# Will this change to a Trainium2 kernel pass its check?

The kernel runs 3 model parts in a row (glmedge, zamba, falcon3) on the 8 cores of one Trainium2 chip. It is written with Tile and Bass and kept as a source tree under src/, which a build step joins into one file. The check builds it, runs it in the instruction-level simulator with the race detector on, and compares the outputs with a reference. The source before the change passes.

## The change

~~~diff
--- a/src/common/arena.py
+++ b/src/common/arena.py
@@ -53,6 +53,8 @@
         self.turn[self.MAIN] += 1
         at = self.MAIN[(self.turn[self.MAIN] - 1) % len(self.MAIN)]
         return [self.psum.tile([P, 512], F32, name=f"{name}_{n}", offset=(at + n) * BANK) for n in range(2)]
+    def main(self, n, name):
+        return self.psum.tile([P, 512], F32, name=name, offset=n * BANK)
     def wide(self, name):
         return self._banks(name, self.SIDE, 2 * BANK, F32)
     def single(self, name, dtype=F32):
--- a/src/glmedge/plan.py
+++ b/src/glmedge/plan.py
@@ -12,6 +12,7 @@
 V, K_T, Q_T = Place("temp_b", 3840, 256, TILES), Place("temp_b", 4608), Place("temp_b", 5376, 512, 2)
 PROBS, PROBS_T, MIXED = Place("temp_b", 6400, 1536, 2), Place("temp_b", 9472, 1536, 2), Place("temp_b", 12544, 512, TILES)
 SILU, HID, HID_T = Place("temp_a", 0, 768, 2), Place("temp_a", 1536, 768, 2), Place("temp_a", 3072, 1536, 2)
+AT_ONCE = 10
 class Glmedge:
     def __init__(self, k):
         self.k, self.w = k, k.of(NAME)
@@ -54,7 +55,10 @@
         k, w = self.k, self.w
         for tile, piece in self.wo.loads(w["w_o"]):
             k.stream.load(tile, piece)
-        for tile, piece in in_turn(self.gate.loads(w["w_gate"]), self.up.loads(w["w_up"])):
-            k.stream.load(tile, piece, run=2 * HIDDEN)
+        for n, (tile, piece) in enumerate(in_turn(self.gate.loads(w["w_gate"]), self.up.loads(w["w_up"]))):
+            if n < AT_ONCE:
+                k.stream.load(tile, piece, run=2 * HIDDEN)
+            else:
+                k.stream.add("gate and up", tile, piece, run=2 * HIDDEN)
         self.down.add("down", w["w_down"])
 
--- a/src/schedule.py
+++ b/src/schedule.py
@@ -44,6 +44,7 @@
     loom = k.loom
     first, second = Side(mlp.factor(k, g, 0)), Side(mlp.factor(k, g, 1))
     loom.until(lambda: first.done, first, last)
+    k.stream.need("gate and up")
     loom.weave(mlp.gate_up(k, g, 0, (0, 1)), second, last)
     k.read_rank()
     z.load_weights()
@@ -69,6 +70,7 @@
         yield wait
         if i in g.turned:
             break
+    yield 6000 if i else 2000
     yield from inproj.factors(k, z, i)
     yield 1000
     yield from end
@@ -98,13 +100,14 @@
         loom.weave(inproj.project_steps_and_states(k, z, i), *filter(None, [before]), *rest)
         first = Side(chain.decays_and_links(k, z, i))
         k.stream.need("values")
-        loom.weave(inproj.project_values(k, z, i), *filter(None, [before]), first, *rest)
+        loom.weave(inproj.project_values(k, z, i, (0, 1)), *filter(None, [before]), first, *rest)
         if before:
             loom.until(lambda: before.done, before, first, *rest)
             k.stream.need("out")
             loom.weave(out.project_out(k, z, i - 1), first, *rest)
             ends.append(Side(first_output() if i == 1 else zamba_finish.finish(k, z, i - 1, g.x2[i - 1])))
             rest = sides + ends
+        loom.weave(inproj.project_values(k, z, i, (2, 3)), first, *rest)
         before = Side(chain.values_and_mix(k, z, i))
         k.stream.need("gate")
         loom.weave(inproj.project_gate(k, z, i), first, before, *rest)
--- a/src/zamba/finish.py
+++ b/src/zamba/finish.py
@@ -1,12 +1,12 @@
 from src.common.exchange import sums
 from src.common.norms import rstd_of_parts
 from src.common.residual import X3, add_parts
-from src.common.types import ALU, BF16, OWN, P, TILES
+from src.common.types import ALU, BF16, OWN, P
 from src.zamba.config import ALL_CHANNELS, EPS
 def finish(k, z, i, x2):
     nc = k.nc
     yield k.exchange.left(("a", i))
-    total = yield from add_parts(k, k.exchange.a[i][:], on_pe=i == TILES - 1)
+    total = yield from add_parts(k, k.exchange.a[i][:], on_pe=i != 1)
     factor = z.stat(3)
     rstd_of_parts(k, factor[:], sums(k.exchange.a[i][:]), ALL_CHANNELS, EPS)
     x3 = z.x3[i] = k.arena.tile(X3, [P, OWN], BF16, "x3", i)
--- a/src/zamba/inproj.py
+++ b/src/zamba/inproj.py
@@ -23,7 +23,7 @@
     k.nc.vector.tensor_tensor(out, raw, row[:].unsqueeze(1).to_broadcast([P, count, P]), ALU.mult)
 def project_steps_and_states(k, z, i):
     nc = k.nc
-    z.u_bank[i] = k.arena.pair("u")
+    z.u_bank[i] = [k.arena.main(n, f"u{n}") for n in range(2)]
     bank = z.u_bank[i][1]
     z.steps[i] = bank[:, P : P + HEADS]
     for n in range(KT):
@@ -33,17 +33,18 @@
         k.stream.mark = nc.tensor.matmul(bank[:, :P], z.wbc[:, n, :], k.exchange.operand(i, n), start=n == 0, stop=n == KT - 1)
         yield P
     to_tokens(k, z, i, z.row[i], slice(TILES_U - 1, TILES_U))
-def project_values(k, z, i):
+def project_values(k, z, i, tiles):
     bank = z.u_bank[i][0]
-    for m in range(TILES_U - 1):
+    for m in tiles:
         for n in range(KT):
             w = z.wval[n, m * P : m * P + P]
             to = bank[:, m * P : m * P + P]
             k.stream.mark = k.nc.tensor.matmul(to, w, k.exchange.operand(i, n), start=n == 0, stop=n == KT - 1)
             yield P
-    to_tokens(k, z, i, z.row[i], slice(0, TILES_U - 1))
+    if m == TILES_U - 2:
+        to_tokens(k, z, i, z.row[i], slice(0, TILES_U - 1))
 def project_gate(k, z, i):
-    bank, _ = k.arena.pair("z")
+    bank = k.arena.main(2, "z")
     for n in range(KT):
         to = bank[:, :CHANNELS]
         k.stream.mark = k.nc.tensor.matmul(to, k.exchange.operand(i, n), z.wz[n], start=n == 0, stop=n == KT - 1)
--- a/src/zamba/out.py
+++ b/src/zamba/out.py
@@ -16,13 +16,12 @@
     nc.vector.tensor_copy(sums(partial[:]), square[:].unsqueeze(1).to_broadcast([P, CORES, 1]))
 def project_out(k, z, i):
     nc, partial, mix_t = k.nc, z.partial, z.mix_t[i]
-    for half in range(2):
-        for c, (bank, copy) in enumerate(zip(k.arena.pair("zout"), (nc.scalar.copy, nc.vector.tensor_copy))):
-            first = half * 1024 + c * 512
-            for m in range(4):
-                w = z.wo[m, slice(first, first + 512)]
-                k.stream.mark = nc.tensor.matmul(bank[:], mix_t[:, m, :], w, start=m == 0, stop=m == 3)
-                yield 512
-            copy(partial[:, first // OWN : first // OWN + 2, :OWN], bank[:].rearrange("p (s c) -> p s c", s=2))
+    for c in range(4):
+        bank, copy = k.arena.main(2 + c % 2, "zout"), (nc.vector.tensor_copy if c % 2 else nc.scalar.copy)
+        for m in range(4):
+            w = z.wo[m, slice(512 * c, 512 * c + 512)]
+            k.stream.mark = nc.tensor.matmul(bank[:], mix_t[:, m, :], w, start=m == 0, stop=m == 3)
+            yield 512
+        copy(partial[:, 2 * c : 2 * c + 2, :OWN], bank[:].rearrange("p (s c) -> p s c", s=2))
     k.exchange.scatter(("a", i), k.exchange.a[i][:], partial[:])
 
~~~

## Review

The diff adds Arena.main in src/common/arena.py, which places PSUM tiles at a fixed bank number instead of rotating pairs through turn. This look reads the whole arena file: which banks belong to MAIN and SIDE, how pairs rotated before, and which other tiles can lie in banks 0 to 3?

~~~text
$ cat -n src/common/arena.py | sed -n '1,80p'
1	from typing import NamedTuple
2	from concourse.bass import MemoryType
3	from src.common.types import BF16, F32, P
4	REGIONS = {
5	    "gate_up": 49152,
6	    "down": 24576,
7	    "qkv": 16384,
8	    "wo": 8192,
9	    "zin": 37120,
10	    "ring_a": 3 * 4128,
11	    "ring_b": 3 * 4128,
12	    "small_x": 1024,
13	    "const": 4288,
14	    "resid": 6784,
15	    "partial": 2 * 4128,
16	    "temp_a": 9216,
17	    "temp_b": 23072,
18	}
19	BANK = 2048
20	class Place(NamedTuple):
21	    region: str
22	    offset: int
23	    size: int = 0
24	    copies: int = 1
25	    def at(self, i):
26	        return START[self.region] + self.offset + (i % self.copies) * self.size
27	def starts():
28	    at, out = 0, {}
29	    for name, size in REGIONS.items():
30	        assert size % 32 == 0, name
31	        out[name] = at
32	        at += size
33	    return out
34	START = starts()
35	class Arena:
36	    MAIN, SIDE, SINGLE = (0, 2), (4,), (6, 7)
37	    def __init__(self, tc, stack):
38	        self.sbuf = stack.enter_context(tc.sbuf_pool(name="arena", bufs=1))
39	        self.psum = stack.enter_context(tc.psum_pool(name="banks", bufs=1))
40	        self.turn = {self.MAIN: 0, self.SIDE: 0, self.SINGLE: 0}
41	    def tile(self, place, shape, dtype, name, i=0):
42	        width = 4 if dtype == F32 else 2
43	        for n in shape[1:]:
44	            width *= n
45	        end = place.offset + (place.size * place.copies if place.size else width)
46	        assert end <= REGIONS[place.region] and (not place.size or width <= place.size), (name, end, width)
47	        return self.sbuf.tile(list(shape), dtype, name=f"{name}_{i}", offset=place.at(i))
48	    def _banks(self, name, slots, size, dtype):
49	        self.turn[slots] += 1
50	        at = slots[(self.turn[slots] - 1) % len(slots)] * BANK
51	        return self.psum.tile([P, size // (4 if dtype == F32 else 2)], dtype, name=name, offset=at)
52	    def pair(self, name):
53	        self.turn[self.MAIN] += 1
54	        at = self.MAIN[(self.turn[self.MAIN] - 1) % len(self.MAIN)]
55	        return [self.psum.tile([P, 512], F32, name=f"{name}_{n}", offset=(at + n) * BANK) for n in range(2)]
56	    def wide(self, name):
57	        return self._banks(name, self.SIDE, 2 * BANK, F32)
58	    def single(self, name, dtype=F32):
59	        return self._banks(name, self.SINGLE, BANK, dtype)
~~~

Arena.pair alternates banks 0-1 and 2-3; SIDE is banks 4-5 and SINGLE 6 and 7. Arena.main takes fixed banks instead. This grep over src/ asks which places take a pair, a wide or a single, and where u_bank, steps, need, add and project_values are used.

~~~text
$ grep -rnE '\.pair\(|\.wide\(|\.single\(|u_bank|z\.steps|\.need\(|stream\.add\(|\.add\(|project_values|project_gate|project_out\(|\.mark' src
src/schedule.py:57:        k.stream.need("down")
src/schedule.py:97:        k.stream.need("states")
src/schedule.py:100:        k.stream.need("values")
src/schedule.py:101:        loom.weave(inproj.project_values(k, z, i), *filter(None, [before]), first, *rest)
src/schedule.py:104:            k.stream.need("out")
src/schedule.py:105:            loom.weave(out.project_out(k, z, i - 1), first, *rest)
src/schedule.py:109:        k.stream.need("gate")
src/schedule.py:110:        loom.weave(inproj.project_gate(k, z, i), first, before, *rest)
src/schedule.py:113:    loom.weave(out.project_out(k, z, 2), *ends)
src/common/stream.py:12:        self.mark = None
src/common/stream.py:25:        if self.mark:
src/common/stream.py:26:            self.k.tc.add_manual_dep(section, self.mark.ins.name, BEHIND, reason="the stream follows PE")
src/common/stream.py:50:            self.k.stream.add(label, tile, piece)
src/common/vectors.py:37:        bank = k.arena.single("vectors_t", BF16)[:].rearrange("p (n f) -> p n f", n=8)
src/common/vectors.py:41:        bank = k.arena.single("spread")
src/common/residual.py:11:        bank = k.arena.single("parts")
src/common/residual.py:25:    bank = k.arena.single("turned", BF16)[:].rearrange("p (n f) -> p n f", n=8)
src/build.py:29:            out.add(n.name)
src/build.py:36:                out.add(n.id)
src/build.py:38:                out.add(n.name)
src/build.py:90:            top and self.strong.add(home)
src/build.py:96:                top and self.strong.add(home)
src/build.py:176:        seen.add(a)
src/build.py:182:        begun.add(name)
src/zamba/mix.py:9:    bank = k.arena.single("val", BF16)
src/zamba/mix.py:16:    both = k.arena.wide("mix")
src/zamba/link.py:6:    bank = k.arena.single("cross")[:].rearrange("p (j f) -> p j f", j=4)
src/zamba/inproj.py:14:    bank = k.arena.single("factor_row")
src/zamba/inproj.py:21:    raw = z.u_bank[i][tiles.start // (TILES_U - 1)][:, : count * P].rearrange("p (m f) -> p m f", m=count)
src/zamba/inproj.py:26:    z.u_bank[i] = k.arena.pair("u")
src/zamba/inproj.py:27:    bank = z.u_bank[i][1]
src/zamba/inproj.py:28:    z.steps[i] = bank[:, P : P + HEADS]
src/zamba/inproj.py:30:        k.stream.mark = nc.tensor.matmul(z.steps[i], k.exchange.operand(i, n), z.wdt[:, n, :], start=n == 0, stop=n == KT - 1)
src/zamba/inproj.py:33:        k.stream.mark = nc.tensor.matmul(bank[:, :P], z.wbc[:, n, :], k.exchange.operand(i, n), start=n == 0, stop=n == KT - 1)
src/zamba/inproj.py:36:def project_values(k, z, i):
src/zamba/inproj.py:37:    bank = z.u_bank[i][0]
src/zamba/inproj.py:42:            k.stream.mark = k.nc.tensor.matmul(to, w, k.exchange.operand(i, n), start=n == 0, stop=n == KT - 1)
src/zamba/inproj.py:45:def project_gate(k, z, i):
src/zamba/inproj.py:46:    bank, _ = k.arena.pair("z")
src/zamba/inproj.py:49:        k.stream.mark = k.nc.tensor.matmul(to, k.exchange.operand(i, n), z.wz[n], start=n == 0, stop=n == KT - 1)
(88 lines in all)
~~~

The arena lines gave the banks but not the order in which the weaves run. The diff splits project_values around project_out in src/schedule.py, so this look reads that file: in which order are banks 0 to 3 written across steps i, and which sides run beside them?

~~~text
$ cat -n src/schedule.py | sed -n '1,80p'
1	from concourse import mybir
2	from src.common.weave import Side, drain
3	from src.falcon3 import chain as falcon3_chain, keys, rope as falcon3_rope
4	from src.falcon3.plan import Falcon3
5	from src.glmedge import attention, finish as glmedge_finish, mlp, prologue, qkv, wo
6	from src.glmedge.plan import Glmedge
7	from src.zamba import chain, finish as zamba_finish, inproj, out
8	from src.zamba.plan import Zamba
9	ENGINES = {getattr(mybir.EngineType, name) for name in ("PE", "Activation", "DVE", "Pool", "SP")}
10	def loads(k, g, z, f):
11	    g.load_first()
12	    g.load_rest()
13	    for layer in (g, z, f):
14	        layer.load_vectors()
15	def attention_part(k, g):
16	    loom, due = k.loom, k.exchange.due
17	    loom.weave(prologue.first_norm(k, g, 0))
18	    attend = []
19	    for i in range(3):
20	        norm = Side(prologue.first_norm(k, g, i + 1) if i < 2 else iter(()))
21	        loom.weave(qkv.project(k, g, i), norm, *attend)
22	        drain(norm)
23	        if i == 0:
24	            g.load_own()
25	            k.vectors.load()
26	        attend.append(Side(attention.attend(k, g, i)))
27	    loom.until(lambda: attend[1].done, *attend)
28	    loom.reach(due["a", 0], *attend)
29	    k.vectors.turn()
30	    loom.weave(wo.attention_out(k, g, 0), attend[2])
31	    norm = Side(wo.second_norm(k, g, 0))
32	    loom.until(lambda: norm.done, norm, attend[2])
33	    loom.reach(due["a", 1], attend[2])
34	    loom.weave(wo.attention_out(k, g, 1), attend[2])
35	    norm = Side(wo.second_norm(k, g, 1))
36	    loom.until(lambda: norm.done and attend[2].done, norm, attend[2])
37	    def last_tile():
38	        yield k.exchange.left(("a", 2))
39	        yield from wo.attention_out(k, g, 2, side=True)
40	        yield from wo.second_norm(k, g, 2)
41	        yield from mlp.factor(k, g, 2)
42	    return Side(last_tile())
43	def mlp_part(k, g, z, f, last):
44	    loom = k.loom
45	    first, second = Side(mlp.factor(k, g, 0)), Side(mlp.factor(k, g, 1))
46	    loom.until(lambda: first.done, first, last)
47	    loom.weave(mlp.gate_up(k, g, 0, (0, 1)), second, last)
48	    k.read_rank()
49	    z.load_weights()
50	    loom.until(lambda: last.done and second.done, second, last)
51	    z.make_constants()
52	    f.make_constants()
53	    sides, keys_0 = [], Side(keys.turn_keys(k, f, 0), 8000)
54	    for i in range(3):
55	        if i < 2:
56	            loom.weave(mlp.gate_up(k, g, i + 1, (0,)), keys_0, *sides)
57	        k.stream.need("down")
58	        loom.weave(mlp.turn_hidden(k, g, i, 0))
59	        loom.weave(mlp.turn_hidden(k, g, i, 1))
60	        loom.weave(mlp.down(k, g, i), *sides)
61	        sides.append(Side(finished(k, g, z, i), 3000 if i < 2 else 0))
62	        if i < 2:
63	            loom.weave(mlp.gate_up(k, g, i + 1, (1,)), keys_0, *sides)
64	    drain(keys_0)
65	    return sides
66	def finished(k, g, z, i):
67	    end = glmedge_finish.finish(k, g, i)
68	    for wait in end:
69	        yield wait
70	        if i in g.turned:
71	            break
72	    yield from inproj.factors(k, z, i)
73	    yield 1000
74	    yield from end
75	def zamba_part(k, g, z, f, sides):
76	    loom = k.loom
77	    z.start()
78	    turned = Side(keys.turn_keys(k, f, 1))
79	    ends, before = [turned], None
80	    def first_output():
~~~

The grep named the takers in src/zamba and src/common, but its output was cut, so the list is incomplete; the read showed mlp.gate_up, mlp.down and keys.turn_keys in the weave. The rest of src/schedule.py is read next: in which order does zamba_part call projections and sides, and what follows it?

~~~text
$ cat -n src/schedule.py | sed -n '75,150p'
75	def zamba_part(k, g, z, f, sides):
76	    loom = k.loom
77	    z.start()
78	    turned = Side(keys.turn_keys(k, f, 1))
79	    ends, before = [turned], None
80	    def first_output():
81	        end = zamba_finish.finish(k, z, 0, g.x2[0])
82	        for wait in end:
83	            if 0 in z.x3:
84	                break
85	            yield wait
86	        yield 3000
87	        while not turned.done:
88	            yield 500
89	        decode = falcon3_chain.decode(k, f, z.x3[0])
90	        yield next(decode)
91	        yield next(decode)
92	        yield from end
93	        yield from decode
94	    for i in range(3):
95	        loom.until(lambda: i in z.row, *sides, *ends)
96	        rest = sides + ends
97	        k.stream.need("states")
98	        loom.weave(inproj.project_steps_and_states(k, z, i), *filter(None, [before]), *rest)
99	        first = Side(chain.decays_and_links(k, z, i))
100	        k.stream.need("values")
101	        loom.weave(inproj.project_values(k, z, i), *filter(None, [before]), first, *rest)
102	        if before:
103	            loom.until(lambda: before.done, before, first, *rest)
104	            k.stream.need("out")
105	            loom.weave(out.project_out(k, z, i - 1), first, *rest)
106	            ends.append(Side(first_output() if i == 1 else zamba_finish.finish(k, z, i - 1, g.x2[i - 1])))
107	            rest = sides + ends
108	        before = Side(chain.values_and_mix(k, z, i))
109	        k.stream.need("gate")
110	        loom.weave(inproj.project_gate(k, z, i), first, before, *rest)
111	        loom.until(lambda: first.done, first, before, *rest)
112	    loom.until(lambda: before.done, before, *ends)
113	    loom.weave(out.project_out(k, z, 2), *ends)
114	    ends.append(Side(zamba_finish.finish(k, z, 2, g.x2[2])))
115	    loom.until(lambda: all(side.done for side in sides + ends), *sides, *ends)
116	def run(k):
117	    g, z, f = Glmedge(k), Zamba(k), Falcon3(k)
118	    with k.tc.manual_schedule(engines=ENGINES):
119	        loads(k, g, z, f)
120	        sides = mlp_part(k, g, z, f, attention_part(k, g))
121	        f.load_weights()
122	        falcon3_rope.spread_zero(k, f)
123	        zamba_part(k, g, z, f, sides)
~~~

zamba_part runs states, values 0-1, out of i-1, values 2-3, then gate, so bank 0 is held open across project_out with first running beside. src/zamba/inproj.py is read next, from the diff: what do to_tokens, z.steps and project_gate leave in the banks, and what does factors do?

~~~text
$ cat -n src/zamba/inproj.py | sed -n '1,62p'
1	from src.common.exchange import sums
2	from src.common.norms import rstd_of_parts
3	from src.common.types import ALU, BF16, F32, KT, P, WIDTH
4	from src.zamba.config import CHANNELS, EPS, HEADS, TAPS
5	from src.zamba.plan import DIAGONAL, FACTOR_ROW, SILU_Z, TILES_U
6	def factors(k, z, i):
7	    nc = k.nc
8	    factor = z.factor[i] = z.stat(i)
9	    rstd_of_parts(k, factor[:], sums(k.exchange.b[i][:]), WIDTH, EPS)
10	    diagonal = k.arena.tile(DIAGONAL, [P, 2, P], BF16, "diagonal", i)
11	    nc.vector.tensor_scalar_mul(diagonal[:, 0, :], k.consts.ident[:], factor[:])
12	    nc.vector.scalar_tensor_tensor(diagonal[:, 1, :], k.consts.ident[:], factor[:], diagonal[:, 0, :], ALU.mult, ALU.subtract)
13	    yield 1500
14	    bank = k.arena.single("factor_row")
15	    for part in range(2):
16	        nc.tensor.matmul(bank[:, :P], k.consts.ones[:], diagonal[:, part, :], start=part == 0, stop=part == 1)
17	    z.row[i] = k.arena.tile(FACTOR_ROW, [P, P], F32, "factor_row", i)
18	    nc.scalar.copy(z.row[i][:], bank[:, :P])
19	def to_tokens(k, z, i, row, tiles):
20	    count = tiles.stop - tiles.start
21	    raw = z.u_bank[i][tiles.start // (TILES_U - 1)][:, : count * P].rearrange("p (m f) -> p m f", m=count)
22	    out = z.u[:, tiles, TAPS - 1 + i * P : TAPS - 1 + i * P + P]
23	    k.nc.vector.tensor_tensor(out, raw, row[:].unsqueeze(1).to_broadcast([P, count, P]), ALU.mult)
24	def project_steps_and_states(k, z, i):
25	    nc = k.nc
26	    z.u_bank[i] = k.arena.pair("u")
27	    bank = z.u_bank[i][1]
28	    z.steps[i] = bank[:, P : P + HEADS]
29	    for n in range(KT):
30	        k.stream.mark = nc.tensor.matmul(z.steps[i], k.exchange.operand(i, n), z.wdt[:, n, :], start=n == 0, stop=n == KT - 1)
31	        yield 50
32	    for n in range(KT):
33	        k.stream.mark = nc.tensor.matmul(bank[:, :P], z.wbc[:, n, :], k.exchange.operand(i, n), start=n == 0, stop=n == KT - 1)
34	        yield P
35	    to_tokens(k, z, i, z.row[i], slice(TILES_U - 1, TILES_U))
36	def project_values(k, z, i):
37	    bank = z.u_bank[i][0]
38	    for m in range(TILES_U - 1):
39	        for n in range(KT):
40	            w = z.wval[n, m * P : m * P + P]
41	            to = bank[:, m * P : m * P + P]
42	            k.stream.mark = k.nc.tensor.matmul(to, w, k.exchange.operand(i, n), start=n == 0, stop=n == KT - 1)
43	            yield P
44	    to_tokens(k, z, i, z.row[i], slice(0, TILES_U - 1))
45	def project_gate(k, z, i):
46	    bank, _ = k.arena.pair("z")
47	    for n in range(KT):
48	        to = bank[:, :CHANNELS]
49	        k.stream.mark = k.nc.tensor.matmul(to, k.exchange.operand(i, n), z.wz[n], start=n == 0, stop=n == KT - 1)
50	        yield CHANNELS
51	    z.silu_z[i] = k.arena.tile(SILU_Z, [P, CHANNELS], BF16, "silu_z", i)
52	    k.tables.silu(z.silu_z[i][:], bank[:, :CHANNELS], scale=z.factor[i][:])
~~~

The order in zamba_part is known, but not what its chains read. In the changed kernel decays_and_links can start before values 2-3 are written, so src/zamba/chain.py, named by schedule.py lines 99 and 108, is read: what does each chain call?

~~~text
$ cat -n src/zamba/chain.py | sed -n '1,80p'
1	from src.zamba.conv import convolve_states, convolve_values
2	from src.zamba.decay import fades, step_sizes
3	from src.zamba.link import links
4	from src.zamba.mix import mix, values_by_token
5	from src.zamba.out import turn_gated
6	def decays_and_links(k, z, i):
7	    steps = step_sizes(k, z, i)
8	    yield 4500
9	    fades(k, z, i, steps)
10	    yield 1000
11	    convolve_states(k, z, i)
12	    yield 2500
13	    links(k, z, i)
14	def values_and_mix(k, z, i):
15	    yield 1200
16	    convolve_values(k, z, i)
17	    yield 1500
18	    with_dt = values_by_token(k, z, i)
19	    yield 1200
20	    while i not in z.silu_z:
21	        yield 300
22	    mix(k, z, i, with_dt)
23	    yield 2000
24	    turn_gated(k, z, i)
~~~

The first grep over src/ was cut, so pair takers in the other folders are still open. This narrower grep asks for the complete list of lines that take pairs or wides and of the stream labels that are added or needed.

~~~text
$ grep -rnE 'arena\.(pair|wide|main)|\bpair\(|\.add\("|\.need\(|psum\.tile|arena\.psum' src
src/schedule.py:57:        k.stream.need("down")
src/schedule.py:97:        k.stream.need("states")
src/schedule.py:100:        k.stream.need("values")
src/schedule.py:104:            k.stream.need("out")
src/schedule.py:109:        k.stream.need("gate")
src/common/arena.py:51:        return self.psum.tile([P, size // (4 if dtype == F32 else 2)], dtype, name=name, offset=at)
src/common/arena.py:52:    def pair(self, name):
src/common/arena.py:55:        return [self.psum.tile([P, 512], F32, name=f"{name}_{n}", offset=(at + n) * BANK) for n in range(2)]
src/common/vectors.py:18:    def pair(self, name, source):
src/zamba/mix.py:16:    both = k.arena.wide("mix")
src/zamba/inproj.py:26:    z.u_bank[i] = k.arena.pair("u")
src/zamba/inproj.py:46:    bank, _ = k.arena.pair("z")
src/zamba/decay.py:21:    bank = k.arena.wide("exponents")
src/zamba/plan.py:32:        v.pair("g_a_zamba", w["g_a"])
src/zamba/plan.py:76:        self.wz.add("gate", w["w_z"])
src/zamba/plan.py:78:        self.wo.add("out", w["w_o"])
src/zamba/out.py:20:        for c, (bank, copy) in enumerate(zip(k.arena.pair("zout"), (nc.scalar.copy, nc.vector.tensor_copy))):
src/glmedge/mlp.py:15:    banks = [k.arena.pair("gate_up") for _ in halves]
src/glmedge/mlp.py:40:        for c, (bank, copy) in enumerate(zip(k.arena.pair("down"), (nc.scalar.copy, nc.vector.tensor_copy))):
src/glmedge/plan.py:49:        self.k.vectors.pair("g_m", self.w["g_m"])
src/glmedge/plan.py:59:        self.down.add("down", w["w_down"])
src/glmedge/attention.py:10:    scores = k.arena.wide("scores")[:].rearrange("p (h s) -> p h s", h=HEADS)
src/glmedge/wo.py:5:    bank = k.arena.wide("wo") if side else k.arena.pair("wo")[0]
src/glmedge/qkv.py:5:    bank, _ = k.arena.pair("qkv")
src/falcon3/chain.py:15:    k.stream.need("falcon3 qkv")
src/falcon3/chain.py:26:    k.stream.need("falcon3 values")
src/falcon3/chain.py:29:    k.stream.need("falcon3 out")
src/falcon3/plan.py:23:        v.pair("g_a_falcon", w["g_a"])
src/falcon3/plan.py:49:            weight.add("falcon3 qkv", w[name])
src/falcon3/plan.py:54:            k.stream.add("falcon3 values", tile, *((tile[:, b, :], source[:, b, :]) for b in range(4)))
src/falcon3/plan.py:57:        self.wo.add("falcon3 out", w["w_o"])
~~~

The first grep showed mark and a call of stream.add in src/common/stream.py; the diff's new label gate and up goes through add and need. This look reads the file: in which order are queued loads issued, what do they wait for, and what does need do when more labels stand in the queue?

~~~text
$ cat -n src/common/stream.py | sed -n '1,75p'
1	from collections import deque
2	from concourse import mybir
3	from src.common.arena import Place
4	from src.common.types import BF16, P
5	DEPTH, RUN = 16, 2048
6	RATE = 220.0
7	BEHIND = mybir.DependencyInfo(mybir.DependencyClass.Sync, mybir.DependencyReason.DATA)
8	class Stream:
9	    def __init__(self, k):
10	        self.k, self.turn, self.queue = k, 0, deque()
11	        self.ring = [k.tc.alloc_semaphore(f"stream_{n}") for n in range(DEPTH)]
12	        self.mark = None
13	    def load(self, tile, *pieces, run=RUN):
14	        sem = self.ring[self.turn % DEPTH]
15	        self.turn += 1
16	        with self.k.tc.tile_critical(name=f"load_{self.turn}", done={(sem, 16 * len(pieces)): [tile]}) as section:
17	            for dst, src in pieces:
18	                self.k.nc.sync.dma_start(dst, src, max_dma_last_dim=run).then_inc(sem, 16)
19	        return section
20	    def add(self, label, tile, *pieces, run=RUN):
21	        self.queue.append((label, tile, pieces, run))
22	    def _next(self):
23	        _, tile, pieces, run = self.queue.popleft()
24	        section = self.load(tile, *pieces, run=run)
25	        if self.mark:
26	            self.k.tc.add_manual_dep(section, self.mark.ins.name, BEHIND, reason="the stream follows PE")
27	        return sum(dst.nbytes() for dst, _ in pieces)
28	    def flow(self):
29	        while True:
30	            yield self._next() / RATE if self.queue else 500
31	    def need(self, label):
32	        while any(one[0] == label for one in self.queue):
33	            self._next()
34	class Weight:
35	    VIEWS = {"tile": "(n p) c -> p n c", "run": "(p n) c -> p n c", "pair": "(r p j) c -> p r j c"}
36	    def __init__(self, k, place, name, rows, columns, each, order="tile"):
37	        self.k, self.each, self.order, self.tiles = k, each, order, []
38	        for first in range(0, rows // P, each):
39	            at = Place(place.region, place.offset + first * columns * 2)
40	            self.tiles.append(k.arena.tile(at, [P, each, columns], BF16, f"{name}_{first}"))
41	    def loads(self, source):
42	        pairs = self.order == "pair"
43	        view = source.rearrange(self.VIEWS[self.order], p=P, **({"j": 2} if pairs else {}))
44	        step = self.each // 2 if pairs else self.each
45	        for i, tile in enumerate(self.tiles):
46	            to = tile[:].rearrange("p (r j) c -> p r j c", j=2) if pairs else tile[:]
47	            yield tile, (to, view[:, i * step : i * step + step])
48	    def add(self, label, source):
49	        for tile, piece in self.loads(source):
50	            self.k.stream.add(label, tile, piece)
51	    def __getitem__(self, at):
52	        n, columns = at if isinstance(at, tuple) else (at, slice(None))
53	        return self.tiles[n // self.each][:, n % self.each, columns]
54	def in_turn(*each):
55	    for loads in zip(*each):
56	        yield from loads
~~~

pair is taken in zamba_part by u, z and zout, and chain.py reads values after they are complete. Hazards named: z.row[i] outliving factors of i+1, single banks under on_pe=True, fixed banks against pending readers, gate and up loads behind PE. This grep asks for the Places, their copies, and users of row, partial, mark and flow.

~~~text
$ grep -rnE 'Place\(.*|\.mark\b|\.flow\(|z\.row|on_pe|FACTOR_ROW|\.partial\b|\bTILES\b.*(==|range|-)' src
src/schedule.py:95:        loom.until(lambda: i in z.row, *sides, *ends)
src/common/arena.py:20:class Place(NamedTuple):
src/common/stream.py:12:        self.mark = None
src/common/stream.py:25:        if self.mark:
src/common/stream.py:26:            self.k.tc.add_manual_dep(section, self.mark.ins.name, BEHIND, reason="the stream follows PE")
src/common/stream.py:39:            at = Place(place.region, place.offset + first * columns * 2)
src/common/consts.py:4:AT = {name: Place("const", 256 * i) for i, name in enumerate(("ident", "upto", "after", "ones", "hide"))}
src/common/consts.py:5:EPSILONS = Place("const", 256 * len(AT))
src/common/vectors.py:4:RAW, TURNED, ROW, SPREAD = Place("const", 1344), Place("const", 1600), Place("const", 1728), Place("const", 2304)
src/common/vectors.py:5:PAIRS_RAW, PAIRS = Place("const", 4160), Place("const", 4192)
src/common/exchange.py:4:RING_A, RING_B = Place("ring_a", 0, 4128, 3), Place("ring_b", 0, 4128, 3)
src/common/exchange.py:5:SMALL = Place("small_x", 0)
src/common/residual.py:6:X1, X2, X3 = Place("resid", 0, 1024, TILES), Place("resid", 3072, 512, TILES), Place("resid", 0, 1024, TILES)
src/common/residual.py:7:SENT, JUNK = Place("resid", 4608, 544, TILES), Place("resid", 6240)
src/common/residual.py:8:PARTIAL, TOTAL = Place("partial", 0, 4128, 2), Place("temp_a", 8192)
src/common/residual.py:9:def add_parts(k, parts, on_pe):
src/common/residual.py:10:    if on_pe:
src/common/kernel.py:19:        self.loom.stream = Side(self.stream.flow())
src/zamba/mix.py:33:    if i < TILES - 1:
src/zamba/inproj.py:5:from src.zamba.plan import DIAGONAL, FACTOR_ROW, SILU_Z, TILES_U
src/zamba/inproj.py:17:    z.row[i] = k.arena.tile(FACTOR_ROW, [P, P], F32, "factor_row", i)
src/zamba/inproj.py:18:    nc.scalar.copy(z.row[i][:], bank[:, :P])
src/zamba/inproj.py:30:        k.stream.mark = nc.tensor.matmul(z.steps[i], k.exchange.operand(i, n), z.wdt[:, n, :], start=n == 0, stop=n == KT - 1)
src/zamba/inproj.py:33:        k.stream.mark = nc.tensor.matmul(bank[:, :P], z.wbc[:, n, :], k.exchange.operand(i, n), start=n == 0, stop=n == KT - 1)
src/zamba/inproj.py:35:    to_tokens(k, z, i, z.row[i], slice(TILES_U - 1, TILES_U))
src/zamba/inproj.py:42:            k.stream.mark = k.nc.tensor.matmul(to, w, k.exchange.operand(i, n), start=n == 0, stop=n == KT - 1)
src/zamba/inproj.py:44:    to_tokens(k, z, i, z.row[i], slice(0, TILES_U - 1))
src/zamba/inproj.py:49:        k.stream.mark = k.nc.tensor.matmul(to, k.exchange.operand(i, n), z.wz[n], start=n == 0, stop=n == KT - 1)
src/zamba/plan.py:6:WZ, WVAL, WBC, WDT, WO = Place("zin", 0), Place("zin", 16384), Place("zin", 32768), Place("zin", 36864), Place("qkv", 0)
src/zamba/plan.py:7:SKIP = Place("const", 3936)
src/zamba/plan.py:8:U, INTER, TAPS_D, SKIP_D = (Place("temp_b", at) for at in (0, 3872, 14592, 19712))
src/zamba/plan.py:9:VAL_T, GATED = Place("temp_b", 4896), Place("temp_b", 4896)
src/zamba/plan.py:10:PUT, GET = Place("temp_b", 5920, 256, TILES), Place("temp_b", 6688)
src/zamba/plan.py:11:VAL_DT, MIX_T, DECAYED = Place("temp_b", 6944), Place("temp_b", 6944), Place("temp_b", 7968, 1024, 2)
src/zamba/plan.py:12:STEPS, FADE, CROSS = Place("temp_b", 10016), Place("temp_b", 10016), Place("temp_b", 12064)
src/zamba/plan.py:13:FACTOR_ROW, DIAGONAL, DECAYS = Place("temp_b", 12832, 512, 2), Place("temp_b", 13856), Place("temp_b", 14368)
src/zamba/plan.py:14:SILU_Z, SMALL, STATS = Place("temp_b", 20736, 1024, 2), Place("temp_b", 22784, 32, 5), Place("temp_b", 14464, 32, 4)
src/zamba/finish.py:9:    total = yield from add_parts(k, k.exchange.a[i][:], on_pe=i == TILES - 1)
src/zamba/out.py:14:    partial = z.partial = k.arena.tile(PARTIAL, [P, CORES, OWN + 2], BF16, "zpartial", i)
src/zamba/out.py:18:    nc, partial, mix_t = k.nc, z.partial, z.mix_t[i]
(65 lines in all)
~~~

The grep of takers showed src/common/residual.py line 11 taking a single for parts, which on_pe in the diff likely selects. This look reads the file: how long is that bank held, does a yield fall between allocation and last read, and what does the PE path read?

~~~text
$ cat -n src/common/residual.py | sed -n '1,50p'
1	from src.common.arena import Place
2	from src.common.exchange import sums
3	from src.common.norms import sum_squares
4	from src.common.transposes import turn
5	from src.common.types import ALU, AXIS, BF16, CORES, F32, OWN, P, TILES
6	X1, X2, X3 = Place("resid", 0, 1024, TILES), Place("resid", 3072, 512, TILES), Place("resid", 0, 1024, TILES)
7	SENT, JUNK = Place("resid", 4608, 544, TILES), Place("resid", 6240)
8	PARTIAL, TOTAL = Place("partial", 0, 4128, 2), Place("temp_a", 8192)
9	def add_parts(k, parts, on_pe):
10	    if on_pe:
11	        bank = k.arena.single("parts")
12	        for r in range(CORES):
13	            k.nc.tensor.matmul(bank[:, :OWN], k.consts.ident[:], parts[:, r, :OWN], start=r == 0, stop=r == CORES - 1)
14	        return bank[:, :OWN]
15	    total = k.arena.tile(TOTAL, [P, OWN], F32, "total")
16	    for at in (slice(n, n + OWN // 4) for n in range(0, OWN, OWN // 4)):
17	        k.nc.vector.tensor_reduce(total[:, at].unsqueeze(2), parts[:, :, at].rearrange("p r c -> p c r"), AXIS.X, ALU.add)
18	        yield 700
19	    return total[:]
20	def send_turned(k, i, x, gain):
21	    nc = k.nc
22	    sent = k.arena.tile(SENT, [P, OWN + 2], BF16, "sent", i)
23	    junk = k.arena.tile(JUNK, [P, OWN], BF16, "junk")
24	    sum_squares(nc, sums(sent[:]), x, junk[:])
25	    bank = k.arena.single("turned", BF16)[:].rearrange("p (n f) -> p n f", n=8)
26	    turn(nc, k.consts, bank, [x[:, j::2] for j in range(2)])
27	    out = sent[:, :OWN].rearrange("p (n f) -> p n f", n=2)
28	    nc.vector.tensor_tensor(out, bank[:, :2, :], gain.unsqueeze(2).to_broadcast([P, 2, P]), ALU.mult)
29	    k.exchange.gather(("b", i), k.exchange.b[i][:], sent[:])
~~~

FACTOR_ROW has copies 2 at 512 bytes, so row i and i+1 lie apart; with on_pe, add_parts returns a single-bank view that its caller still has to read. The diff's src/zamba/finish.py is read next: do yields or other takers of a single stand between add_parts and the last read of total?

~~~text
$ cat -n src/zamba/finish.py | sed -n '1,45p'
1	from src.common.exchange import sums
2	from src.common.norms import rstd_of_parts
3	from src.common.residual import X3, add_parts
4	from src.common.types import ALU, BF16, OWN, P, TILES
5	from src.zamba.config import ALL_CHANNELS, EPS
6	def finish(k, z, i, x2):
7	    nc = k.nc
8	    yield k.exchange.left(("a", i))
9	    total = yield from add_parts(k, k.exchange.a[i][:], on_pe=i == TILES - 1)
10	    factor = z.stat(3)
11	    rstd_of_parts(k, factor[:], sums(k.exchange.a[i][:]), ALL_CHANNELS, EPS)
12	    x3 = z.x3[i] = k.arena.tile(X3, [P, OWN], BF16, "x3", i)
13	    nc.vector.scalar_tensor_tensor(x3[:], total, factor[:], x2[:], ALU.mult, ALU.add)
14	    arrived = k.exchange.b[i]
15	    k.root.send(arrived[:], lambda r: arrived[:, r, :OWN], x3[:])
16	    yield 12000
17	    k.root.store((k.outs[1][i * P : i * P + P, :].rearrange("p (r c) -> p r c", c=OWN), arrived[:, :, :OWN]))
~~~

src/zamba/finish.py has no yield between add_parts and the read of total at line 13, so on_pe holds no single across other sides. Still open are the deferred loads: which weights and loads occupy the gate_up, zin and qkv regions, who calls stream.load directly, and which PE instructions set stream.mark?

~~~text
$ grep -rnE 'Weight\(|stream\.load\(|Place\("(gate_up|down|zin|qkv|wo)"|stream\.mark =|in_turn\(|^(HIDDEN|KT|TAPS|OWN|TILES)\b|load_(first|rest|own|weights)\(' src
src/schedule.py:11:    g.load_first()
src/schedule.py:12:    g.load_rest()
src/schedule.py:24:            g.load_own()
src/schedule.py:49:    z.load_weights()
src/schedule.py:121:        f.load_weights()
src/common/stream.py:54:def in_turn(*each):
src/common/types.py:8:TILES = 3
src/common/types.py:11:OWN = WIDTH // CORES
src/common/types.py:12:KT = WIDTH // P
src/zamba/config.py:6:TAPS = 4
src/zamba/inproj.py:30:        k.stream.mark = nc.tensor.matmul(z.steps[i], k.exchange.operand(i, n), z.wdt[:, n, :], start=n == 0, stop=n == KT - 1)
src/zamba/inproj.py:33:        k.stream.mark = nc.tensor.matmul(bank[:, :P], z.wbc[:, n, :], k.exchange.operand(i, n), start=n == 0, stop=n == KT - 1)
src/zamba/inproj.py:42:            k.stream.mark = k.nc.tensor.matmul(to, w, k.exchange.operand(i, n), start=n == 0, stop=n == KT - 1)
src/zamba/inproj.py:49:        k.stream.mark = k.nc.tensor.matmul(to, k.exchange.operand(i, n), z.wz[n], start=n == 0, stop=n == KT - 1)
src/zamba/plan.py:6:WZ, WVAL, WBC, WDT, WO = Place("zin", 0), Place("zin", 16384), Place("zin", 32768), Place("zin", 36864), Place("qkv", 0)
src/zamba/plan.py:63:    def load_weights(self):
src/zamba/plan.py:65:        self.wz, self.wval = (Weight(k, at, name, WIDTH, CHANNELS, 2, "pair") for at, name in ((WZ, "wz"), (WVAL, "wval")))
src/zamba/plan.py:77:        self.wo = Weight(k, WO, "zwo", CHANNELS, WIDTH, 1)
src/zamba/out.py:24:                k.stream.mark = nc.tensor.matmul(bank[:], mix_t[:, m, :], w, start=m == 0, stop=m == 3)
src/glmedge/config.py:5:HIDDEN = 768
src/glmedge/mlp.py:21:                k.stream.mark = nc.tensor.matmul(to[:, :HALF], x, w[n, at], start=n == 0, stop=n == KT - 1)
src/glmedge/mlp.py:44:                k.stream.mark = nc.tensor.matmul(bank[:], g.hid_t[i][:, m, :], w, start=m == 0, stop=m == BLOCKS - 1)
src/glmedge/plan.py:6:WQ, WK, WV = Place("qkv", 0), Place("qkv", 8192), Place("qkv", 12288)
src/glmedge/plan.py:7:WO, GATE, UP, DOWN = Place("wo", 0), Place("gate_up", 0), Place("gate_up", 24576), Place("down", 0)
src/glmedge/plan.py:8:X, X_OWN = Place("down", 0, 4096, TILES), Place("zin", 32768)
src/glmedge/plan.py:21:        self.wq, self.wk, self.wv = (Weight(k, at, name, WIDTH, n, 8, "run") for at, name, n in ((WQ, "wq", 256), (WK, "wk", P), (WV, "wv", P)))
src/glmedge/plan.py:22:        self.wo = Weight(k, WO, "wo", WIDTH, OWN, 8)
src/glmedge/plan.py:23:        self.gate, self.up = (Weight(k, at, name, WIDTH, HIDDEN, 2, "pair") for at, name in ((GATE, "gate"), (UP, "up")))
src/glmedge/plan.py:24:        self.down = Weight(k, DOWN, "down", HIDDEN, WIDTH, 1)
src/glmedge/plan.py:31:    def load_first(self):
src/glmedge/plan.py:33:        load = lambda *args: k.stream.load(*args, run=4096)
src/glmedge/plan.py:50:    def load_own(self):
src/glmedge/plan.py:53:    def load_rest(self):
src/glmedge/plan.py:56:            k.stream.load(tile, piece)
src/glmedge/plan.py:57:        for tile, piece in in_turn(self.gate.loads(w["w_gate"]), self.up.loads(w["w_up"])):
src/glmedge/plan.py:58:            k.stream.load(tile, piece, run=2 * HIDDEN)
src/glmedge/wo.py:8:        k.stream.mark = nc.tensor.matmul(bank[:, :OWN], mixed, g.wo[n], start=n == 0, stop=n == KT - 1)
src/glmedge/qkv.py:10:            k.stream.mark = nc.tensor.matmul(bank[:, at], x, w[n], start=first, stop=last, skip_group_check=True)
src/falcon3/plan.py:5:WQ, WK, WV, WO = Place("gate_up", 0), Place("gate_up", 16384), Place("gate_up", 24576), Place("gate_up", 32768)
src/falcon3/plan.py:6:VALUES, KEYS_T = Place("down", 0), (Place("wo", 0), Place("down", 16384))
(44 lines in all)
~~~

The grep showed gate and up at gate_up 0 and 24576, falcon3 weights in gate_up, its VALUES and KEYS_T in down and wo, and no falcon3 Place in zin. Weight tiles of gate and up are made at src/glmedge/plan.py line 23, apart from the load time. Ring semaphore reuse and the exchange code stayed unread. Does the changed kernel pass?

## Verdict

1. The change fixes PSUM banks (u in 0 and 1, z in 2, zout in 2 and 3), splits project_values around project_out, queues late gate and up loads, delays factors and uses PE for more sums.
2. Banks: Arena.pair alternated 0-1 and 2-3. The grep shows u, z and zout as the pair takers in src/zamba; the others are in src/glmedge. Bank 0 stays with u across project_out, which takes 2 and 3. z is read by silu at inproj.py 52 before zout takes bank 2. Bank 1 is read by chain i, and schedule.py 111 waits for first.done before the next u. Closed.
3. Values: values_and_mix(i) starts after both halves; decays_and_links calls convolve_states. Row i and i+1 have separate slots (FACTOR_ROW, 512, copies 2). Row 2 shares with row 0, but finished(2) is delayed by 6000 and finished(0) by 2000. Likely closed.
4. on_pe: the single is read at finish.py 13 with no yield after add_parts, so no side takes the slot between. Closed.
5. Loads: need("gate and up") precedes the first gate_up, the queue is first in, first out, and PE marks are earlier instructions. No falcon3 Place lies in zin, so wval remains for the later half. Closed, except that reuse of the 16 ring semaphores was not read and stays open.
6. The risk that weighs most is bank 0 held across project_out; it comes out safe.

Forecast: passes.

## The check

~~~text
tile_stack_glmedge_zamba_falcon3.py: 47 modules, 1500 lines
Relative error of output 0 in the simulator: 4.297e-03
Relative error of output 1 in the simulator: 6.472e-03
Relative error of output 2 in the simulator: 7.220e-03
1 passed
~~~

## What the pass rests on

The changed kernel passes. Its safety likely rests most on zout staying out of bank 0 while u waits there for values 2-3. The run does not show how Tile treats an access to a tile whose bytes a later tile took. Which library lines speak of releases and of waiting for tile slots?

~~~text
$ grep -rnE 'waiting for tile slot|[Rr]eleas.*(tile|slot)|use after|after release|overlap' lib/concourse
(library or docs, not printed)
~~~

The output was not printed, so it does not show how Tile treats a tile whose bytes a later tile took. This patch puts zout into banks 0 and 1, with copies and order kept, in every call of project_out. Does a zout in bank 0 stop the build while u is half written?

Arena.main(2 + c % 2) in src/zamba/out.py keeps zout out of bank 0, where u of step i waits between project_values for tiles 0-1 and for tiles 2-3. With main(c % 2), zout is placed there while u still has PE writes and the to_tokens read to come, later in the order of the trace. The slot can be free only after u's last access, and `manual_schedule` with PE among its engines keeps PE in the written order here, so zout would wait for u and u for PE behind zout. The build should likely report a deadlock on the tile slot.

~~~diff
--- a/src/zamba/out.py
+++ b/src/zamba/out.py
@@ -17,7 +17,7 @@
 def project_out(k, z, i):
     nc, partial, mix_t = k.nc, z.partial, z.mix_t[i]
     for c in range(4):
-        bank, copy = k.arena.main(2 + c % 2, "zout"), (nc.vector.tensor_copy if c % 2 else nc.scalar.copy)
+        bank, copy = k.arena.main(c % 2, "zout"), (nc.vector.tensor_copy if c % 2 else nc.scalar.copy)
         for m in range(4):
             w = z.wo[m, slice(512 * c, 512 * c + 512)]
             k.stream.mark = nc.tensor.matmul(bank[:], mix_t[:, m, :], w, start=m == 0, stop=m == 3)
~~~

Tile's scheduler should refuse this at the build as a deadlock, with zout waiting for the slot of u in bank 0, whose remaining matmuls stand behind zout's on PE.

~~~text
tile_stack_glmedge_zamba_falcon3.py: 47 modules, 1500 lines
E   concourse.bass_interp.DeadlockException: Deadlock detected!
E   Tile zout_2277 (needed by I-2278, InstMatmult from src/zamba/out.py:23) is waiting for a slot of tag 'offset=0 bytes=2048 bufs=1 align_bytes=32' of pool 'banks' (bufs=1); all of that tag's slots are held by u0_2127.
E   If the tiles on a line above must be live at the same time, raise bufs= for their tag or give some of them another tag.
E   If tiles on the same bytes must be live at the same time, give one of them other bytes, for example with offset= or a larger ring window.
Core 0 deadlocked waiting for tile slot zout_2277 (space=PSUM, bytes=262144, tag=Some("offset=0 bytes=2048 bufs=1 align_bytes=32_banks_98")) in I-2278
(cores stuck: [0]; every core's waits and its program are in check.log)
1 failed
~~~

## Why

In the changed src/schedule.py, project_out(i - 1) stands between the two halves of project_values(i), so u0 in bank 0 still has matmuls and the to_tokens read to come. The change passes with zout in banks 2 and 3. With main(c % 2) the build was refused: the matmul at src/zamba/out.py:23 needed zout_2277, whose slot u0_2127 held, and u0's remaining matmuls are written after it on PE. That run bears out the bank choice; the runs do not isolate the deferred loads, the on_pe sums or the added yield, and reuse of the stream semaphores stayed open. In these runs, zout on u0's bank between u0's matmuls was refused, while the versions that passed kept zout off that bank there or had u0's accesses written before project_out.

Read before the verdict: src/common/arena.py:1-80, src/schedule.py:1-80, src/schedule.py:75-150, src/zamba/inproj.py:1-62, src/zamba/chain.py:1-80, src/common/stream.py:1-75, src/common/residual.py:1-50, src/zamba/finish.py:1-45.
